# Will this change to a Trainium2 kernel pass its check?

The kernel runs 3 model parts in a row (commandr, nemotron, minicpmd) on the 8 cores of one Trainium2 chip. It is written with Tile and Bass and kept as a source tree under src/, which a build step joins into one file. The check builds it, runs it in the instruction-level simulator with the race detector on, and compares the outputs with a reference. The source before the change passes.

## The change

~~~diff
--- a/src/commandr/plan.py
+++ b/src/commandr/plan.py
@@ -22,8 +22,8 @@
     "c_mixT": (3072, "c_ff0", "n_att"),
     "c_hidT": (5376, "c_ff0", "n_att"),
     "c_part": (2048, "c_out0", "n_att", 5),
-    "c_xown": (1024, "c_ff0", "n_gap", 3),
-    "c_d": (1024, "c_out0", "n_gap", 3),
+    "c_xown": (1024, "c_ff0", "n_gap2", 3),
+    "c_d": (1024, "c_out0", "n_gap2", 3),
     "c_land": (2048, "c_ff6", "hand", 6),
     "y0": (1024, "c_out0", "end", 3),
 }
--- a/src/common/rows.py
+++ b/src/common/rows.py
@@ -38,14 +38,14 @@
         out.append((xh[0:n], n))
     return out
 def flip_rows(pg, out, rows):
-    nc, f, at, place, moves = pg.nc, pg.bank("r_flip", [P, 1024], BF), 0, 0, []
+    nc, place, moves = pg.nc, 0, []
     for x, n in rows:
-        chunks, each = x.shape[1], n // 8
+        f, chunks, each = pg.bank("r_flip", [P, 1024], BF), x.shape[1], n // 8
         for c in range(chunks):
-            nc.tensor.transpose(out=f[:, at + n * c : at + n * (c + 1)], in_=x[:, c, :], identity=pg.const["ident"][0:n, 0:n])
-        src = f[:, at : at + n * chunks].rearrange("p (c i q) -> p c q i", c=chunks, q=8)
+            nc.tensor.transpose(out=f[:, n * c : n * (c + 1)], in_=x[:, c, :], identity=pg.const["ident"][0:n, 0:n])
+        src = f[:, 0 : n * chunks].rearrange("p (c i q) -> p c q i", c=chunks, q=8)
         moves.append((out[:, :, place : place + each].rearrange("p (c q) i -> p c q i", q=8), src))
-        at, place = at + n * chunks, place + each
+        place += each
     for copy, (dst, src) in zip((nc.vector.tensor_copy, nc.scalar.copy), moves):
         copy(out=dst, in_=src)
 
--- a/src/common/tokens.py
+++ b/src/common/tokens.py
@@ -10,12 +10,6 @@
             for token in range(first + r * each, first + (r + 1) * each):
                 table[r, token % P, token // P] = 1.0
     return table
-def pick_table():
-    table = np.zeros((CORES, 8, 32), np.float32)
-    for r in range(CORES):
-        for i in range(8):
-            table[r, i, 8 * (i % 4) + r] = 1.0
-    return table
 def load_table(pg, name, table):
     from_core = pg.nc.inline_tensor(table, name=name)
     out = pg.sb(name, list(table.shape[1:]), F32)
--- a/src/minicpmd/latents.py
+++ b/src/minicpmd/latents.py
@@ -5,21 +5,20 @@
     rows = pg.kept["m_rot"] = pg.sb("m_rot", [P, ST, MINE, R])
     src = pg.ins["minicpmd_rot_past"]
     pg.stream.fill("m_rot", rows, [(rows[:, :, b, :], src[b].rearrange("(p s) c -> p s c", p=P)) for b in range(MINE)])
-def flip_pair(pg, pair, busy=0):
+def flip_pair(pg, pair):
     nc, ident, latT = pg.nc, pg.const["ident"][:], pg.sb(f"m_latT{pair}", [P, 2, 2, ST * P])
     pg.kept["m_latT", pair] = latT
     for i in range(2):
         (lat,) = pg.stream.take(f"m.lat{2 * pair + i}")
         for half in range(2):
             for s0 in range(0, ST, 8):
-                f = pg.bank(f"l_flip{pair}", [P, 1024], BF)
+                f = pg.bank("l_flip", [P, 1024], BF)
                 for s in range(8):
                     nc.tensor.transpose(out=f[:, P * s : P * (s + 1)], in_=lat[:, s0 + s, P * half : P * (half + 1)], identity=ident)
-                copy, busy = nc.scalar.copy if busy > 0 else pg.evac.copy, busy - 1
-                copy(out=latT[:, i, half, P * s0 : P * (s0 + 8)], in_=f[:])
+                pg.evac.copy(out=latT[:, i, half, P * s0 : P * (s0 + 8)], in_=f[:])
                 yield 8 * FLIP_NS
     pg.kept["latents done"] = pair
-def first(pg):
+def flips(pg):
     while "n_gap" not in pg.kept:
         yield None
     yield from flip_pair(pg, 0)
@@ -27,20 +26,18 @@
     rotT, ukT = pg.sb("m_rotT", [P, ST * P]), pg.sb("m_ukT", [NOPE, HEADS, C])
     pg.kept["m_T"] = (rotT, ukT)
     for s0 in range(0, ST, 8):
-        f = pg.bank("l_flip0", [P, 1024], BF)
+        f = pg.bank("l_flip", [P, 1024], BF)
         for s in range(8):
             nc.tensor.transpose(out=f[:, P * s : P * (s + 1)], in_=rows[:, s0 + s].rearrange("p b r -> p (b r)"), identity=ident)
         pg.evac.copy(out=rotT[:, P * s0 : P * (s0 + 8)], in_=f[:])
         yield 8 * FLIP_NS
     for half in range(2):
-        f = pg.bank("l_flip0", [P, 1024], BF)
+        f = pg.bank("l_flip", [P, 1024], BF)
         for h in range(HEADS):
             nc.tensor.transpose(out=f[0:NOPE, P * h : P * (h + 1)], in_=uk[:, half, NOPE * h : NOPE * (h + 1)], identity=ident)
         pg.evac.copy(out=ukT[:, :, P * half : P * (half + 1)], in_=f[0:NOPE, 0 : P * HEADS].rearrange("p (h c) -> p h c", c=P))
         yield 5 * FLIP_NS
+    yield from flip_pair(pg, 1)
     pg.kept["latents begun"] = True
-def second(pg):
-    while "m_q" not in pg.kept:
-        yield None
-    yield from flip_pair(pg, 1, 5)
+    yield 1
 
--- a/src/minicpmd/layer.py
+++ b/src/minicpmd/layer.py
@@ -11,24 +11,21 @@
 def run(pg, meeting, first, y, begun, between, stored):
     nc, g_a, g_m = pg.nc, pg.const["minicpmd_g_a"], pg.const["minicpmd_g_m"]
     pg.stage("m_in")
-    pg.stream.hold(meeting.gather((y[:], first, "R i n -> S (R i) n", {})))
-    third, got, mixT, every = meet(pg)
-    pg.spare.fill(19000, warm=False)
-    down = newtok.project(pg, first, g_a)
-    pg.spare.fill(2000)
+    pieces = [(y[:, 1024 * c : 1024 * (c + 1)], first[:, c, :], "R (g i) f -> S (R i) (g f)", dict(i=MINE)) for c in range(3)]
+    pg.stream.hold(meeting.gather(*pieces))
+    pg.spare.fill(5000, warm=False)
     pg.spare.until(lambda: "y1 parts" in pg.kept)
     nc.sync.dma_start(out=pg.outs[1][0:B, :], in_=y[:], cond=pg.pid == 0)
     h = pg.sb("m_h", [P, KT, B])
     entry.flip_gain(pg, h[:], y[:, 0:D], g_a)
     pg.stage("m_q")
-    pg.kept["m_q"] = True
+    third, got, mixT, every = meet(pg)
     acc = query.project(pg, h)
     scale = entry.spread_scale(pg, entry.row_scale(pg, y[:, 0:D], D, EPS))
     rotT, ukT = pg.kept["m_T"]
     send = query.to_latents(pg, acc, scale, ukT, pg.kept["m_turn"])
     query.scatter(pg, third, got, send)
-    lat, key, lat_row = newtok.finish(pg, down)
-    pg.spare.fill(8000)
+    lat, key, lat_row = newtok.finish(pg, newtok.project(pg, first, g_a))
     new_T = newtok.flip(pg, lat, key)
     q_lat, q_rot = query.arrive(pg, got)
     pg.stage("m_att0")
--- a/src/minicpmd/newtok.py
+++ b/src/minicpmd/newtok.py
@@ -1,11 +1,31 @@
-from src.common.base import ALU, BF, F32, P
+from src.common.base import ACTF, ALU, BF, F32, P
+from src.common.rsqrt import rsqrt
 from src.minicpmd.config import C, D, EPS, KT, MINE, R
-from src.minicpmd.entry import flip_gain, row_scale
+from src.minicpmd.entry import one, row_scale
+WIDE = 256
+def columns(pg, first, gain):
+    nc, f, hm = pg.nc, pg.bank("m_flip", [P, 1024], BF), pg.sb("m_hm", [P, KT, MINE])
+    for c in range(3):
+        for h in range(2):
+            at, groups = 16 * (2 * c + h), 4 if c < 2 else 2
+            nc.tensor.transpose(out=f[:, at : at + 16], in_=first[:, c, P * h : P * (h + 1)], identity=pg.const["ident"][0:16, 0:16])
+            ks = slice(8 * c, 8 * c + 2 * groups)
+            by = gain[:, ks].rearrange("p (g h) -> p g h", h=2)[:, :, h].unsqueeze(2).to_broadcast([P, groups, MINE])
+            out = hm[:, ks, :].rearrange("p (g h) i -> p g h i", h=2)[:, :, h, :]
+            nc.vector.tensor_tensor(out=out, in0=f[:, at : at + MINE * groups].rearrange("p (g i) -> p g i", i=MINE), in1=by, op=ALU.mult)
+    return hm
+def own_scale(pg, first):
+    nc, sums, sq = pg.nc, pg.sb("m_own_sums", [16, 2], F32), pg.sb("m_own_sq", [16, 2 * WIDE])
+    for n, rows, chunks in ((0, 16, slice(0, 2)), (1, 8, slice(2, 3))):
+        src = first[0:rows, chunks, :].rearrange("p c f -> p (c f)")
+        nc.scalar.activation(out=sq[0:rows, 0 : src.shape[1]], in_=src, func=ACTF.Square, accum_out=sums[0:rows, n : n + 1])
+    acc, scale = pg.bank("m_acc"), one(pg, MINE)
+    for n, rows in ((0, 16), (1, 8)):
+        nc.tensor.matmul(out=acc[0:MINE, 0:1], lhsT=pg.const["m_own"][0:rows, :], rhs=sums[0:rows, n : n + 1], start=n == 0, stop=n == 1)
+    rsqrt(pg, scale[:], acc[0:MINE, 0:1], EPS, 1.0 / D)
+    return scale
 def project(pg, first, gain):
-    nc, hm = pg.nc, pg.sb("m_hm", [P, KT, MINE])
-    flip_gain(pg, hm[:], first[:, 0:D], gain)
-    scale = row_scale(pg, first[:, 0:D], D, EPS)
-    (w,) = pg.stream.take("m.kv")
+    nc, hm, scale, (w,) = pg.nc, columns(pg, first, gain), own_scale(pg, first), pg.stream.take("m.kv")
     acc = pg.bank("m_acc")
     for k in range(KT):
         nc.tensor.matmul(out=acc[0:MINE, 0 : C + R], lhsT=hm[:, k, :], rhs=w[:, k, :], start=k == 0, stop=k == KT - 1)
--- a/src/minicpmd/plan.py
+++ b/src/minicpmd/plan.py
@@ -3,7 +3,7 @@
 BUFFERS = {
     "m_rot": (4096, "c_out1", "n_gap"),
     "m_latT0": (16384, "n_gap", "m_att0"),
-    "m_latT1": (16384, "m_q", "m_att1"),
+    "m_latT1": (16384, "n_gap2", "m_att1"),
     "m_rotT": (4096, "n_gap", "m_att1"),
     "m_ukT": (2560, "n_gap", "m_q"),
     "m_row": (64, "c_norm", "c_ff0", 2),
@@ -11,18 +11,20 @@
     "m_swap": (256, "c_qkv", "c_ff0"),
     "m_turn_part": (128, "c_qkv", "c_ff0"),
     "m_turn": (64, "c_qkv", "m_q"),
-    "m_angles": (32, "c_norm", "m_in", 2),
-    "m_gain_c": (512, "c_norm", "m_in"),
-    "m_y": (6144, "n_down", "m_mix"),
-    "m_warm": (16, "m_in", "m_in", 2),
+    "m_angles": (32, "c_norm", "m_q", 2),
+    "m_gain_c": (512, "c_norm", "m_q"),
+    "m_y": (6144, "n_gap2", "m_mix"),
+    "m_warm": (16, "m_q", "m_q", 2),
     "m_sq": (5120, "m_in", "m_q"),
     "m_sq2": (5120, "m_mix", "m_down"),
     "m_one": (4, "m_in", "m_gu", 12),
     "m_diag": (128, "m_in", "m_gu"),
     "m_scale": (128, "m_in", "m_gu", 2),
     "m_h": (1280, "m_in", "m_gu", 2),
-    "m_hm": (160, "m_in", "m_q"),
-    "m_down": (1152, "m_in", "m_q"),
+    "m_hm": (160, "m_q", "m_q"),
+    "m_own_sums": (8, "m_q", "m_q"),
+    "m_own_sq": (1024, "m_q", "m_q"),
+    "m_down": (1152, "m_q", "m_q"),
     "m_new": (512, "m_in", "m_q"),
     "m_key": (256, "m_in", "m_q"),
     "m_key_t": (64, "m_in", "m_q", 2),
@@ -30,7 +32,7 @@
     "m_new_row": (2048, "m_in", "m_att1"),
     "m_q": (320, "m_in", "m_q"),
     "m_send": (2880, "m_q", "m_q"),
-    "m_got": (2304, "m_in", "m_q"),
+    "m_got": (2304, "m_q", "m_q"),
     "m_q_lat": (1024, "m_in", "m_att1"),
     "m_q_rot": (512, "m_in", "m_att1"),
     "m_extra": (8, "m_att0", "m_att1", 2),
@@ -40,11 +42,11 @@
     "m_key_new": (256, "m_att0", "m_att1", 2),
     "m_ctxT": (752, "m_att0", "m_mix"),
     "m_mix": (1280, "m_att1", "m_mix"),
-    "m_mixT": (5120, "m_in", "m_mix"),
+    "m_mixT": (5120, "m_q", "m_mix"),
     "m_y_own": (640, "m_att1", "m_mix"),
     "m_left": (1280, "m_att1", "m_mix"),
     "m_x2_own": (640, "m_mix", "m_down"),
-    "m_x2": (5120, "m_in", "end"),
+    "m_x2": (5120, "m_q", "end"),
     "m_gu": (896, "m_gu", "m_gu", 2),
     "m_glu_t": (768, "m_gu", "m_gu", 2),
     "m_glu_a": (768, "m_gu", "m_gu", 2),
@@ -54,8 +56,7 @@
     "m_all": (10240, "m_down", "end"),
 }
 BANKS = {
-    "l_flip0": (4, 5),
-    "l_flip1": (6, 7),
+    "l_flip": (4, 5),
     "m_flip": (0, 7),
     "m_acc": (2, 3, 4, 5),
     "m_scores": (2, 3, 4, 5),
@@ -71,8 +72,8 @@
 def loads(ins):
     q, kv, o, gate, up, down = (ins[f"minicpmd_w_{n}"] for n in ("q", "kv", "o", "gate", "up", "down"))
     uv = ins["minicpmd_w_uv"].rearrange("(k p) h e -> p k (h e)", p=128)
-    out = [("m.kv", [k_tiles(kv, 0, KT, 0, C + R)], "m_in"), ("m.q", [k_tiles(q, 0, KT, 0, q.shape[1])], "m_q")]
-    out += cache(ins, (2, 3)) + [("m.uv", [uv], "m_mix"), ("m.o", [k_tiles(o, 0, KT, 0, OUT)], "m_mix")]
+    out = [("m.q", [k_tiles(q, 0, KT, 0, q.shape[1])], "m_q"), ("m.kv", [k_tiles(kv, 0, KT, 0, C + R)], "m_q")]
+    out += [("m.uv", [uv], "m_mix"), ("m.o", [k_tiles(o, 0, KT, 0, OUT)], "m_mix")]
     for i, (n0, n1) in enumerate(((0, 384), (384, FF))):
         out += [(f"m.{n}{i}", [k_tiles(w, 0, KT, n0, n1)], "m_gu") for n, w in (("gate", gate), ("up", up))]
     full = FF // 128
--- a/src/minicpmd/tables.py
+++ b/src/minicpmd/tables.py
@@ -1,4 +1,4 @@
-from src.common.base import ALU, BF, F32
+from src.common.base import ALU, BF, F32, X
 from src.common.consts import half_swap
 from src.minicpmd.config import C, MINE, NOPE, R
 HALF = R // 2
@@ -28,4 +28,6 @@
     nc.vector.tensor_scalar(out=part, in0=swap, scalar1=cols[1], scalar2=None, op0=ALU.mult)
     nc.vector.scalar_tensor_tensor(out=turn, in0=eye, scalar=cols[0], in1=part, op0=ALU.mult, op1=ALU.add)
     pg.kept["m_turn"] = turn
+    own = pg.const["m_own"] = pg.sb("m_own", [16, MINE], F32)
+    nc.vector.reduce_sum(out=own[:], in_=pg.const["ident_f"][0:16, 0:16].rearrange("p (g i) -> p i g", i=MINE), axis=X)
 
--- a/src/nemotron/down.py
+++ b/src/nemotron/down.py
@@ -1,40 +1,55 @@
-from src.common.base import ALU, P
+from src.common.base import ALU, P, X
 from src.nemotron.config import CHUNK, CHUNKS, FIRST, FT
 from src.nemotron.out import ROWS
 MATMUL_NS = 265
+def pickers(pg):
+    nc, ident, one, landed = pg.nc, pg.const["ident"], pg.sb("n_pick", [FIRST, 2, 4, 4]), pg.sb("n_pick_land", [P, 16])
+    nc.gpsimd.tensor_copy(out=one[:], in_=ident[0:FIRST, 0:FIRST].rearrange("p (i g h) -> p h g i", g=4, h=2))
+    with nc.allow_low_precision("zeros and ones"):
+        nc.vector.reduce_sum(out=landed[:], in_=ident[:].rearrange("p (r m) -> p m r", m=16), axis=X)
+    pg.const["n_pick"], pg.const["n_pick_land"] = one, landed
+def meet(pg, also):
+    land, warm = pg.sb("n_first_land", [P, CHUNKS * 256]), [pg.sb("n_warm2", [8, 8]) for _ in range(2)]
+    pg.nc.vector.memset(warm[0][:], 0.0)
+    return pg.exchange.scatter((warm[1][:], warm[0][:], "R S f -> S R f", {}), also=[land[:], *also], sends=2 + len(also)), land
 def residual(pg, x1):
-    nc, hi, lo, both = pg.nc, pg.sb("n_hi", [FIRST, CHUNKS, P]), pg.sb("n_lo", [FIRST, CHUNKS, P]), pg.sb("n_hl", [8, 8, CHUNKS, P])
+    nc, hi, lo = pg.nc, pg.sb("n_hi", [FIRST, CHUNKS, P]), pg.sb("n_lo", [FIRST, CHUNKS, P])
     nc.vector.tensor_copy(out=hi[:], in_=x1[0:FIRST])
     nc.vector.tensor_tensor(out=lo[:], in0=x1[0:FIRST], in1=hi[:], op=ALU.subtract)
-    for half, src in enumerate((hi, lo)):
-        for i in range(4):
-            row = 4 * half + i
-            nc.gpsimd.dma_start(out=both[row : row + 1].rearrange("p q c f -> p q (c f)"), in_=src[8 * i : 8 * i + 8].rearrange("p c f -> p (c f)"))
-    return both
-def first(pg, hidT, both, y1, also):
+    return hi, lo
+def first(pg, hidT, halves, meeting, land):
     nc, acc = pg.nc, pg.bank("n_first", (P, CHUNKS + 1, 256))
-    w = [pg.stream.take(f"n.down{c}")[0] for c in range(CHUNKS)]
-    for k in range(FT + 1):
-        for c in range(CHUNKS):
+    for c in range(CHUNKS):
+        (w,) = pg.stream.take(f"n.down{c}")
+        for k in range(FT):
             for g in range(4):
-                out = acc[32 * g : 32 * (g + 1), c, :]
-                if k < FT:
-                    nc.tensor.matmul(out=out, lhsT=hidT[:, k, 0:FIRST], rhs=w[c][:, k, 256 * g : 256 * (g + 1)], start=k == 0 and c != 1, stop=False, skip_group_check=True)
-                else:
-                    nc.tensor.matmul(out=out, lhsT=pg.const["pick"][:], rhs=both[:, 2 * g : 2 * g + 2, c, :], start=False, stop=True, skip_group_check=True)
-    part = pg.sb("n_first", [P, CHUNKS, 256])
-    for cs in (slice(0, 2), slice(2, 3)):
+                right = w[:, k, 256 * g : 256 * (g + 1)]
+                nc.tensor.matmul(out=acc[32 * g : 32 * (g + 1), c, :], lhsT=hidT[:, k, 0:FIRST], rhs=right, start=k == 0 and c != 1, stop=k == FT - 1, skip_group_check=True)
+    part, pairs = pg.sb("n_first", [P, CHUNKS, 256]), (slice(0, 2), slice(2, 3))
+    for cs in pairs:
         pg.evac.copy(out=part[:, cs, :], in_=acc[:, cs, :])
-    items = [(y1[:, c, :], part[:, c, :], "R (g i S) f -> S i (g f)", dict(g=4, i=4)) for c in range(CHUNKS)]
-    return pg.exchange.reduce(*items, also=also, sends=1 + len(also))
+    meeting.scatter((land[:], part[:].rearrange("p c f -> p (c f)"), "R (g S i) n -> S (R g i) n", dict(g=4, i=4)))
+    sums, rows = pg.bank("n_sums", (P, CHUNKS + 1, 256))[0:16], pg.sb("y1_first", [16, CHUNKS, 256])
+    for cs in pairs:
+        for h in range(2):
+            for n, half in enumerate(halves):
+                left = pg.const["n_pick"][:, h].rearrange("p g i -> p (g i)")
+                nc.tensor.matmul(out=sums[:, cs, P * h : P * (h + 1)], lhsT=left, rhs=half[:, cs, :], start=h == n == 0, stop=False, skip_group_check=True)
+    pg.spare.fill(4500)
+    for cs in pairs:
+        flat = land[:, 256 * cs.start : 256 * cs.stop]
+        nc.tensor.matmul(out=sums[:, cs, :].rearrange("p c f -> p (c f)"), lhsT=pg.const["n_pick_land"][:], rhs=flat, start=False, stop=True, skip_group_check=True)
+    nc.vector.tensor_copy(out=rows[:, 0:2, :], in_=sums[:, 0:2, :])
+    nc.scalar.copy(out=rows[:, 2, :], in_=sums[:, 2, :])
+    return rows
 def rest(pg):
     while "n_hidT" not in pg.kept:
         yield None
     hidT, _, _ = pg.kept["n_hidT"]
     nc, w = pg.nc, [pg.stream.take(f"n.down{c}")[0] for c in range(CHUNKS)]
-    d, items = [pg.sb("n_d", [P, CHUNKS, P]) for _ in range(2)], []
+    d, items, smalls = [pg.sb("n_d", [P, CHUNKS, P]) for _ in range(2)], [], pg.sb("n_small", [FIRST * CHUNKS, CHUNK])
     for c in range(CHUNKS):
-        part, small = pg.sb("n_rest", [P, CHUNK]), pg.sb("n_small", [FIRST, CHUNK])
+        part, small = pg.sb("n_rest", [P, CHUNK]), smalls[FIRST * c : FIRST * (c + 1)]
         for n0 in range(0, CHUNK, 512):
             acc = pg.bank("rest_acc")
             for k in range(FT):
@@ -56,8 +71,10 @@
         items += [
             (d[0][32:P, c, :], part[0:96, :], ROWS, dict(i=12, q=8)),
             (d[1][0:32, c, :], part[96:P, :], ROWS, dict(i=4, q=8)),
-            (d[1][32:64, c, :], small[:], ROWS, dict(i=4, q=8)),
+            (d[1][32:64, c, :], small, ROWS, dict(i=4, q=8)),
         ]
+        if c < CHUNKS - 1:
+            pg.stage(f"m_in{c + 1}")
         yield MATMUL_NS * FT // 2
     pg.kept["n_rest"] = (d, items)
     pg.kept["y1 parts"] = True
--- a/src/nemotron/layer.py
+++ b/src/nemotron/layer.py
@@ -51,8 +51,9 @@
     sums, hT = Fold(pg, "n_land", CHUNKS, False), hidden(pg)
     meeting = out.meet(pg, sums, [hT[:]])
     heads(pg, qk, v, mixT)
+    pg.stage("n_wo")
     out.project(pg, mixT, sums, meeting)
-    pg.stage("n_wo")
+    pg.stage("n_gap")
     pg.kept["n_gap"] = True
     x1 = [pg.sb("n_x1", [P, CHUNKS, P], F32) for _ in range(2)]
     def add():
@@ -61,17 +62,17 @@
         for b, (x, n) in enumerate(rows):
             nc.vector.tensor_tensor(out=x1[b][0:n], in0=sums.sums(b), in1=x, op=ALU.add)
     spread(pg, meeting, [(x1[0][:], P), (x1[1][0:64], 64)], "m", hT, (2500, 900, 1800, 9000), add)
-    pg.stage("n_gap")
+    pg.stage("n_gap2")
+    meeting, land = down.meet(pg, also())
     pg.spare.until(lambda: "latents begun" in pg.kept)
-    both = down.residual(pg, x1[0])
+    halves = down.residual(pg, x1[0])
     left()
     between()
     hidT = pg.sb("n_hidT", [P, FT, T])
     ffn.up(pg, hT, hidT)
     pg.stage("n_down")
     y1 = [pg.sb("y1", [P, CHUNKS, P]) for _ in range(2)]
-    first = pg.sb("y1_first", [4, CHUNKS, 1024])
-    meeting = down.first(pg, hidT, both, first[:], also())
     pg.kept["n_hidT"] = (hidT, x1, y1)
-    return y1, first[:].rearrange("p c f -> p (c f)"), meeting
+    first = down.first(pg, hidT, halves, meeting, land)
+    return y1, first, meeting
 
--- a/src/nemotron/plan.py
+++ b/src/nemotron/plan.py
@@ -11,7 +11,7 @@
     "n_mask0": (256, "c_qkv", "n_att"),
     "n_mask1": (128, "c_qkv", "n_att"),
     "n_swap": (256, "c_qkv", "n_qkv"),
-    "n_h_own": (1152, "hand", "n_gap", 2),
+    "n_h_own": (1152, "hand", "n_gap2", 2),
     "n_hT": (9216, "c_ff6", "n_up2"),
     "n_raw": (1920, "n_qkv", "n_att"),
     "n_qk": (1536, "n_qkv", "n_att"),
@@ -22,26 +22,28 @@
     "n_warm": (16, "n_att", "n_att", 2),
     "n_land": (2048, "n_att", "n_gap", 6),
     "n_x1": (1536, "n_wo", "m_mix", 2),
-    "n_hi": (768, "n_gap", "n_down"),
-    "n_lo": (768, "n_gap", "n_down"),
-    "n_hl": (6144, "n_gap", "n_down"),
+    "n_warm2": (16, "n_gap2", "n_gap2", 2),
+    "n_hi": (768, "n_gap2", "n_down"),
+    "n_lo": (768, "n_gap2", "n_down"),
+    "n_first_land": (1536, "n_gap2", "n_down"),
     "n_pos": (768, "n_up0", "n_up2", 3),
-    "n_hidT": (3456, "n_up0", "m_in"),
+    "n_hidT": (3456, "n_up0", "m_in2"),
     "n_first": (1536, "n_down", "m_in"),
     "n_rest": (2048, "n_down", "m_att0", 3),
-    "n_small": (2048, "n_down", "m_att0", 3),
+    "n_small": (2048, "n_down", "m_att0"),
     "y1": (768, "n_down", "end", 2),
-    "y1_first": (6144, "n_down", "m_in"),
+    "y1_first": (1536, "n_down", "m_q"),
 }
 BANKS = {
     "n_qkv": (4, 5, 6, 7, 0),
     "up_acc": (2, 3, 4, 5),
     "n_first": (0,),
+    "n_sums": (4,),
     "rest_acc": (6, 7),
 }
 def loads(ins):
     q, k, v, o, up, down = (ins[f"nemotron_w_{n}"] for n in ("q", "k", "v", "o", "up", "down"))
     out = [("n.qkv", [k_tiles(w, 0, KT, 0, w.shape[1]) for w in (q, k, v)], "n_qkv"), ("n.o", [k_tiles(o, 0, HEADS, 0, o.shape[1])], "n_wo")]
     out += [(f"n.up{i}", [k_tiles(up, 0, KT, 384 * i, 384 * (i + 1))], f"n_up{i}") for i in range(FF // 384)]
-    return out + [(f"n.down{c}", [k_tiles(down, 0, FF // 128, CHUNK * c, CHUNK * (c + 1))], "m_in") for c in range(CHUNKS)]
+    return out + [(f"n.down{c}", [k_tiles(down, 0, FF // 128, CHUNK * c, CHUNK * (c + 1))], ("m_in", "m_in1", "m_in2")[c]) for c in range(CHUNKS)]
 
--- a/src/plan.py
+++ b/src/plan.py
@@ -5,8 +5,8 @@
 from src.nemotron import plan as nemotron
 STAGES = (
     "c_norm", "c_qkv", *(f"c_ff{j}" for j in range(7)), "c_out0", "c_out1", "c_out2", "hand",
-    "n_qkv", "n_att", "n_wo", "n_gap", "n_up0", "n_up1", "n_up2", "n_down",
-    "m_in", "m_q", "m_att0", "m_att1", "m_mix", "m_gu", "m_down", "end",
+    "n_qkv", "n_att", "n_wo", "n_gap", "n_gap2", "n_up0", "n_up1", "n_up2", "n_down",
+    "m_in", "m_in1", "m_in2", "m_q", "m_att0", "m_att1", "m_mix", "m_gu", "m_down", "end",
 )
 PACES = {"c_norm": 4, "c_ff0": 8, "c_out2": 2, "hand": 1, "n_qkv": 6, "n_wo": 4, "n_up0": 6, "n_down": 2, "m_q": 3, "m_att0": 6, "m_att1": 6, "m_mix": 2, "m_gu": 4}
 ALL = ("c_norm", "end")
@@ -19,12 +19,13 @@
     "ones_f": (512, *ALL),
     "own": (12, *ALL),
     "own32": (64, *ALL),
-    "pick": (64, *ALL),
+    "n_pick": (64, *ALL),
+    "n_pick_land": (32, *ALL),
+    "m_own": (16, *ALL),
     "warm": (16, "c_ff0", "c_out0", 4),
     "fold_pick0": (2048, "c_norm", "n_gap"),
     "fold_pick1": (1024, "c_norm", "n_gap"),
     "fold_f": (64, "c_norm", "c_ff0", 2),
-    "pick_f": (128, *ALL),
     "col_rows0": (256, "c_norm", "c_norm"),
     "columns0": (288, *ALL),
     **{f"rs_{x}": (32, *ALL, 2) for x in ("v", "y", "i", "t", "h")},
@@ -45,10 +46,10 @@
     **nemotron.BUFFERS,
     **minicpmd.BUFFERS,
 }
-BANKS = {"flip": (2, 3), "fold": (6, 7), "warm": (1,), "swap": (2, 3), "scores": (4,), "n_scores": (4, 5), "mix": (1,), "r_acc": (0,), "r_flip": (1,), "m_scores2": (2,), **commandr.BANKS, **nemotron.BANKS, **minicpmd.BANKS}
+BANKS = {"flip": (2, 3), "fold": (6, 7), "warm": (1,), "swap": (2, 3), "scores": (4,), "n_scores": (4, 5), "mix": (1,), "r_acc": (0,), "r_flip": (1, 7), "m_scores2": (2,), **commandr.BANKS, **nemotron.BANKS, **minicpmd.BANKS}
 def loads(ins):
     second = nemotron.loads(ins)
-    return commandr.loads(ins) + second[:2] + minicpmd.early(ins) + second[2:] + minicpmd.loads(ins)
+    return commandr.loads(ins) + second[:2] + minicpmd.early(ins) + second[2:5] + minicpmd.cache(ins, (2, 3)) + second[5:] + minicpmd.loads(ins)
 def memory(ins):
     return Plan(STAGES, BUFFERS, sizes(loads(ins)))
 def vectors(ins):
--- a/src/schedule.py
+++ b/src/schedule.py
@@ -21,9 +21,9 @@
     const["group8"] = consts.group_mean(pg, 8)
     const["ones_f"] = consts.ones(pg)
     const["fold"] = fold.pickers(pg)
-    own, pick = tokens.load_table(pg, "own", tokens.own_table()), tokens.load_table(pg, "pick_f", tokens.pick_table())
-    const["pick"], const["own32"] = pg.sb("pick", [8, 32]), pg.sb("own32", [32, 32])
-    nc.gpsimd.tensor_copy(out=const["pick"][:], in_=pick[:])
+    own = tokens.load_table(pg, "own", tokens.own_table())
+    const["own32"] = pg.sb("own32", [32, 32])
+    nemotron_down.pickers(pg)
     nc.gpsimd.tensor_scalar(out=const["own32"][:], in0=const["ident"][0:32, 0:32], scalar1=own[0:32, 0:1], scalar2=None, op0=mybir.AluOpType.mult)
 class Tables:
     def __init__(self, pg):
@@ -42,7 +42,7 @@
     pg.evac, pg.exchange = Evac(pg.nc), Exchange(tc)
     pg.pid = pg.nc.partition_id()
     pg.pid_slice = lambda n, first=0: bass.ds(pg.pid * n + first, n)
-    pg.spare = Spare(pg, commandr.rest(pg), latents.first(pg), nemotron_down.rest(pg), latents.second(pg))
+    pg.spare = Spare(pg, commandr.rest(pg), latents.flips(pg), nemotron_down.rest(pg))
     engines = {mybir.EngineType.PE, mybir.EngineType.Pool, mybir.EngineType.Activation, mybir.EngineType.DVE}
     with Arena(pg, plan.memory(ins), plan.BANKS) as pg.arena, tc.manual_schedule(engines=engines):
         pg.stream = Stream(pg, plan.loads(ins), plan.PACES)
~~~

## Review

The diff adds stages, moves tile lifetimes and, in src/nemotron/layer.py, starts the second exchange named meeting with down.meet instead of down.first. Where are stages, spare work, exchange waits and holds called, so that the changed order can be followed?

~~~text
$ grep -rnE 'pg\.stage\(|def stage|spare\.(fill|until)|stream\.(hold|take|fill)|exchange\.|class |def (hold|take|fill|until|bank|sb|gather|scatter|reduce|also|spread|meet)\b' src
src/nemotron/down.py:16:    w = [pg.stream.take(f"n.down{c}")[0] for c in range(CHUNKS)]
src/nemotron/down.py:29:    return pg.exchange.reduce(*items, also=also, sends=1 + len(also))
src/nemotron/down.py:34:    nc, w = pg.nc, [pg.stream.take(f"n.down{c}")[0] for c in range(CHUNKS)]
src/nemotron/down.py:66:    pg.exchange.reduce(*pg.kept["n_rest"][1], stream="rest")
src/nemotron/layer.py:16:def spread(pg, meeting, rows, norm, hT, gaps, add):
src/nemotron/layer.py:18:    pg.spare.fill(gaps[0])
src/nemotron/layer.py:22:    pg.spare.fill(gaps[2])
src/nemotron/layer.py:25:    pg.stream.hold(wait)
src/nemotron/layer.py:27:    pg.spare.fill(gaps[3])
src/nemotron/layer.py:39:        pg.spare.fill(1500)
src/nemotron/layer.py:44:    pg.stage("hand")
src/nemotron/layer.py:46:    pg.spare.until(lambda: "y0 parts" in pg.kept)
src/nemotron/layer.py:47:    pg.stage("n_qkv")
src/nemotron/layer.py:50:    pg.stage("n_att")
src/nemotron/layer.py:55:    pg.stage("n_wo")
src/nemotron/layer.py:64:    pg.stage("n_gap")
src/nemotron/layer.py:65:    pg.spare.until(lambda: "latents begun" in pg.kept)
src/nemotron/layer.py:71:    pg.stage("n_down")
src/nemotron/ffn.py:8:            pg.stage(f"n_up{j // 3}")
src/nemotron/ffn.py:9:        (w,) = pg.stream.take(f"n.up{j // 3}")
src/nemotron/qkv.py:5:    nc, (q, kk, vv), waiting = pg.nc, pg.stream.take("n.qkv"), []
src/nemotron/out.py:4:def meet(pg, fold, also):
src/nemotron/out.py:7:    return pg.exchange.scatter((warm[1][:], warm[0][:], "R S f -> S R f", {}), also=[*fold.outs(), *also], sends=CHUNKS + 2)
src/nemotron/out.py:9:    nc, (w,) = pg.nc, pg.stream.take("n.o")
src/nemotron/out.py:21:    pg.stream.hold(wait)
src/schedule.py:28:class Tables:
src/commandr/norm.py:11:            pg.stream.fill(f"c.x{t}_{i}", x, [(x[:].unsqueeze(1), src.unsqueeze(1))])
src/commandr/layer.py:24:    pg.stage("c_norm")
src/commandr/layer.py:34:    pg.stage("c_qkv")
src/commandr/layer.py:37:    pg.stage("c_ff0")
src/commandr/layer.py:44:    pg.exchange.scatter((warm[1][:], warm[0][:], WARM, {}), stream="warm")
src/commandr/layer.py:45:    def meet():
src/commandr/layer.py:48:        pg.kept["c_meet"] = pg.exchange.scatter((warm[3][:], warm[2][:], WARM, {}), also=[*sums.outs(), *also()], sends=len(EARLY) + 2)
src/commandr/layer.py:53:        pg.stage(f"c_out{c}")
src/commandr/ffn.py:10:            pg.stage(f"c_ff{j}")
src/commandr/ffn.py:21:            (w,) = pg.stream.take(f"c.{name}{j // WIDE}")
src/commandr/qkv.py:11:        q, kk, v = pg.stream.take(f"c.qkv{k // GROUP}")
src/commandr/out.py:12:    nc, (o, d), part = pg.nc, pg.stream.take(f"c.out{c}"), pg.sb("c_part", [P, CHUNK])
src/commandr/out.py:26:def reduce(pg, d, c, rows, stream):
src/commandr/out.py:33:    pg.exchange.reduce(*items, stream=stream)
(101 lines in all)
~~~

The 40 lines shown stopped before src/common and src/minicpmd, so the definitions of stage, hold and exchange were not shown. Where under src/common do the classes and the methods for banks, tiles and stream stand?

~~~text
$ grep -rnE '^class |^def |    def ' src/common
src/common/tokens.py:6:def own_table():
src/common/tokens.py:13:def pick_table():
src/common/tokens.py:19:def load_table(pg, name, table):
src/common/rank0.py:6:def mask_to_first(home, rank):
src/common/rank0.py:8:def local_copies(out, src):
src/common/rank0.py:13:def send_in(pg, c, recv, pieces):
src/common/rank0.py:29:def send(pg, pieces, stream):
src/common/base.py:7:class Program:
src/common/base.py:8:    def __init__(self, tc, ins, outs):
src/common/base.py:13:    def stage(self, name):
src/common/base.py:15:    def sb(self, name, shape, dtype=BF):
src/common/base.py:17:    def bank(self, name, shape=(P, 512), dtype=F32):
src/common/arena.py:4:class Plan:
src/common/arena.py:5:    def __init__(self, stages, buffers, loads):
src/common/arena.py:25:    def _gap(self, size, first, last):
src/common/arena.py:32:class Arena:
src/common/arena.py:33:    def __init__(self, pg, plan, banks):
src/common/arena.py:37:    def __enter__(self):
src/common/arena.py:40:    def __exit__(self, *exc):
src/common/arena.py:43:    def _next(self, name, copies):
src/common/arena.py:47:    def sb(self, name, shape, dtype):
src/common/arena.py:50:    def load(self, key, shape, dtype):
src/common/arena.py:52:    def bank(self, name, shape, dtype):
src/common/stream.py:7:def grains(loads):
src/common/stream.py:16:def sizes(loads):
src/common/stream.py:18:class Cut:
src/common/stream.py:19:    def __init__(self):
src/common/stream.py:21:    def add(self, view, tile):
src/common/stream.py:24:    def __getitem__(self, index):
src/common/stream.py:28:class Stream:
src/common/stream.py:29:    def __init__(self, pg, loads, paces):
src/common/stream.py:33:    def hold(self, wait):
src/common/stream.py:35:    def behind(self, instruction):
src/common/stream.py:38:    def enter(self, stage):
src/common/stream.py:47:    def fill(self, key, tile, copies):
src/common/stream.py:69:    def take(self, key):
src/common/stream.py:71:def k_tiles(w, k0, k1, n0, n1):
src/common/rows.py:3:def load_vector(pg, name, vec, chunks):
src/common/rows.py:9:def layer_norm(pg, rows, eps, gain, bias, gap):
src/common/rows.py:40:def flip_rows(pg, out, rows):
(97 lines in all)
~~~

The list puts tile and bank placement in src/common/arena.py lines 4 to 52. The diff changes many lifetimes in the plan.py files. How does Plan give addresses, and what does a BANKS tuple mean?

~~~text
$ cat -n src/common/arena.py | sed -n '1,62p'
1	from concourse import bass
2	LINE, BANK = 32, 2048
3	LIMIT = 206 * 1024
4	class Plan:
5	    def __init__(self, stages, buffers, loads):
6	        self.order, self.placed = {s: i for i, s in enumerate(stages)}, []
7	        self.buffers, self.loads = {}, {}
8	        sized = []
9	        for name, (size, first, last, *copies) in buffers.items():
10	            each, n = -(-size // LINE) * LINE, (copies or [1])[0]
11	            sized.append((each * n, name, each, self.order[first], self.order[last], n))
12	        for total, name, each, first, last, n in sorted(sized, key=lambda b: (b[3] - b[4], -b[0], b[1])):
13	            at = self._gap(total, first, last)
14	            assert at is not None, f"arena: no room for {name}"
15	            self.placed.append((at, total, first, last))
16	            self.buffers[name] = (at, each, n)
17	        begin = 0
18	        for key, size, last, *earliest in loads:
19	            size, last = -(-size // LINE) * LINE, self.order[last]
20	            begin = max([begin, *(self.order[e] for e in earliest)])
21	            begin, at = next(((s, a) for s in range(begin, last + 1) if (a := self._gap(size, s, last)) is not None), (None, None))
22	            assert at is not None, f"arena: no room for load {key}"
23	            self.placed.append((at, size, begin, last))
24	            self.loads[key] = (at, begin)
25	    def _gap(self, size, first, last):
26	        at = 0
27	        for lo, hi in sorted((o, o + n) for o, n, f, l in self.placed if f <= last and first <= l):
28	            if at + size <= lo:
29	                break
30	            at = max(at, hi)
31	        return at if at + size <= LIMIT else None
32	class Arena:
33	    def __init__(self, pg, plan, banks):
34	        self.plan, self.banks, self.turn, self.stage = plan, banks, {}, 0
35	        self.sbuf = pg.tc.tile_pool(name="arena", bufs=1)
36	        self.psum = pg.tc.tile_pool(name="banks", bufs=1, space=bass.MemoryType.PSUM)
37	    def __enter__(self):
38	        self.sb_pool, self.ps_pool = self.sbuf.__enter__(), self.psum.__enter__()
39	        return self
40	    def __exit__(self, *exc):
41	        self.psum.__exit__(*exc)
42	        self.sbuf.__exit__(*exc)
43	    def _next(self, name, copies):
44	        turn = self.turn.get(name, 0)
45	        self.turn[name] = (turn + 1) % copies
46	        return turn
47	    def sb(self, name, shape, dtype):
48	        at, each, copies = self.plan.buffers[name]
49	        return self.sb_pool.tile(list(shape), dtype, name=name, offset=at + each * self._next(name, copies))
50	    def load(self, key, shape, dtype):
51	        return self.sb_pool.tile(list(shape), dtype, name="w", offset=self.plan.loads[key][0])
52	    def bank(self, name, shape, dtype):
53	        firsts = self.banks[name]
54	        return self.ps_pool.tile(list(shape), dtype, name=name, offset=BANK * firsts[self._next(name, len(firsts))])
~~~

arena.py lines 12 to 31 place tiles by stage range, and tile() gives a fixed offset. The diff's old first in down.py split rows as (g i S); the new scatter splits as (g S i), while hidT stays in src/nemotron/ffn.py. Which column order does ffn.up give hidT, and which banks and stages does it use?

~~~text
$ cat -n src/nemotron/ffn.py | sed -n '1,40p'
1	from src.common.base import ACTF, ALU, F32, P
2	from src.common.pipeline import Pipeline
3	from src.nemotron.config import FT, KT, T
4	def up(pg, hT, hidT):
5	    pipe = Pipeline(pg, "n_up")
6	    for j in range(FT):
7	        if j % 3 == 0:
8	            pg.stage(f"n_up{j // 3}")
9	        (w,) = pg.stream.take(f"n.up{j // 3}")
10	        acc, n0, pos = pg.bank("up_acc"), P * (j % 3), pg.sb("n_pos", [P, T], F32)
11	        def evacuate(scalar, vector, done, acc=acc, pos=pos, j=j):
12	            scalar.signal(scalar.after(1).activation(out=pos[:], in_=acc[:, 0:T], func=ACTF.Relu))
13	            src = pos[:].rearrange("p (r i) -> p r i", r=8)
14	            out = hidT[:, j, :].rearrange("p (i r) -> p r i", r=8)
15	            vector.signal(vector.after(other=1).tensor_tensor(out=out, in0=src, in1=src, op=ALU.mult))
16	            done[(scalar.own, 1)] = [acc]
17	            done[(vector.own, 1)] = [pos, hidT]
18	        pairs = ((w[:, k, n0 : n0 + P], hT[:, :, k, :]) for k in range(KT))
19	        pipe.accumulate(acc[:, 0:T], pairs, tiles=[*w.tiles, hT], then=evacuate)
~~~

ffn.py lines 13 and 14 answer it: pos is (r i) and hidT becomes (i r), so hidT column is 8i+r; up_acc and n_pos are used. The new (g S i) reads column 4S+i for core S. Hazards: that mapping, stage lifetimes, collective send counts, banks 4 and 7. From own_table in the tokens.py hunk: which tokens does core r own, and did pick_table agree with column 8i+r?

~~~text
$ cat -n src/common/tokens.py | sed -n '1,24p'
1	import numpy as np
2	from src.common.base import CORES, F32, P
3	RUNS = ((0, 4, 0), (32, 12, 4), (128, 8, 16), (192, 8, 24), (256, 16, 32))
4	PLACES = 24
5	TILE_RUNS = (RUNS[0:2], RUNS[2:4], RUNS[4:5])
6	def own_table():
7	    table = np.zeros((CORES, P, len(TILE_RUNS)), np.float32)
8	    for first, each, _ in RUNS:
9	        for r in range(CORES):
10	            for token in range(first + r * each, first + (r + 1) * each):
11	                table[r, token % P, token // P] = 1.0
12	    return table
13	def pick_table():
14	    table = np.zeros((CORES, 8, 32), np.float32)
15	    for r in range(CORES):
16	        for i in range(8):
17	            table[r, i, 8 * (i % 4) + r] = 1.0
18	    return table
19	def load_table(pg, name, table):
20	    from_core = pg.nc.inline_tensor(table, name=name)
21	    out = pg.sb(name, list(table.shape[1:]), F32)
22	    pg.nc.gpsimd.dma_start(out=out[:], in_=from_core[pg.pid_slice(1), :, :].rearrange("o p t -> (o p) t"))
23	    return out
~~~

The hidT order stands in ffn.py lines 13 and 14. How does the old reduce pattern of src/nemotron/down.py divide hidT columns among cores?

~~~text
$ cat -n src/nemotron/down.py | sed -n '1,76p'
1	from src.common.base import ALU, P
2	from src.nemotron.config import CHUNK, CHUNKS, FIRST, FT
3	from src.nemotron.out import ROWS
4	MATMUL_NS = 265
5	def residual(pg, x1):
6	    nc, hi, lo, both = pg.nc, pg.sb("n_hi", [FIRST, CHUNKS, P]), pg.sb("n_lo", [FIRST, CHUNKS, P]), pg.sb("n_hl", [8, 8, CHUNKS, P])
7	    nc.vector.tensor_copy(out=hi[:], in_=x1[0:FIRST])
8	    nc.vector.tensor_tensor(out=lo[:], in0=x1[0:FIRST], in1=hi[:], op=ALU.subtract)
9	    for half, src in enumerate((hi, lo)):
10	        for i in range(4):
11	            row = 4 * half + i
12	            nc.gpsimd.dma_start(out=both[row : row + 1].rearrange("p q c f -> p q (c f)"), in_=src[8 * i : 8 * i + 8].rearrange("p c f -> p (c f)"))
13	    return both
14	def first(pg, hidT, both, y1, also):
15	    nc, acc = pg.nc, pg.bank("n_first", (P, CHUNKS + 1, 256))
16	    w = [pg.stream.take(f"n.down{c}")[0] for c in range(CHUNKS)]
17	    for k in range(FT + 1):
18	        for c in range(CHUNKS):
19	            for g in range(4):
20	                out = acc[32 * g : 32 * (g + 1), c, :]
21	                if k < FT:
22	                    nc.tensor.matmul(out=out, lhsT=hidT[:, k, 0:FIRST], rhs=w[c][:, k, 256 * g : 256 * (g + 1)], start=k == 0 and c != 1, stop=False, skip_group_check=True)
23	                else:
24	                    nc.tensor.matmul(out=out, lhsT=pg.const["pick"][:], rhs=both[:, 2 * g : 2 * g + 2, c, :], start=False, stop=True, skip_group_check=True)
25	    part = pg.sb("n_first", [P, CHUNKS, 256])
26	    for cs in (slice(0, 2), slice(2, 3)):
27	        pg.evac.copy(out=part[:, cs, :], in_=acc[:, cs, :])
28	    items = [(y1[:, c, :], part[:, c, :], "R (g i S) f -> S i (g f)", dict(g=4, i=4)) for c in range(CHUNKS)]
29	    return pg.exchange.reduce(*items, also=also, sends=1 + len(also))
30	def rest(pg):
31	    while "n_hidT" not in pg.kept:
32	        yield None
33	    hidT, _, _ = pg.kept["n_hidT"]
34	    nc, w = pg.nc, [pg.stream.take(f"n.down{c}")[0] for c in range(CHUNKS)]
35	    d, items = [pg.sb("n_d", [P, CHUNKS, P]) for _ in range(2)], []
36	    for c in range(CHUNKS):
37	        part, small = pg.sb("n_rest", [P, CHUNK]), pg.sb("n_small", [FIRST, CHUNK])
38	        for n0 in range(0, CHUNK, 512):
39	            acc = pg.bank("rest_acc")
40	            for k in range(FT):
41	                right = w[c][:, k, n0 : n0 + 512]
42	                nc.tensor.matmul(out=acc[:], lhsT=hidT[:, k, FIRST : FIRST + P], rhs=right, start=k == 0, stop=k == FT - 1)
43	                if k in (2, 5):
44	                    pg.spare.open = True
45	                    yield MATMUL_NS * 3
46	            pg.spare.open = False
47	            pg.evac.copy(out=part[:, n0 : n0 + 512], in_=acc[:])
48	            yield MATMUL_NS * 3
49	        acc = pg.bank("rest_acc")
50	        for k in range(FT):
51	            for g in range(4):
52	                right = w[c][:, k, 256 * g : 256 * (g + 1)]
53	                nc.tensor.matmul(out=acc[32 * g : 32 * (g + 1), 0:256], lhsT=hidT[:, k, FIRST + P :], rhs=right, start=k == 0, stop=k == FT - 1)
54	        for g in range(4):
55	            pg.evac.copy(out=small[:, 256 * g : 256 * (g + 1)], in_=acc[32 * g : 32 * (g + 1), 0:256])
56	        items += [
57	            (d[0][32:P, c, :], part[0:96, :], ROWS, dict(i=12, q=8)),
58	            (d[1][0:32, c, :], part[96:P, :], ROWS, dict(i=4, q=8)),
59	            (d[1][32:64, c, :], small[:], ROWS, dict(i=4, q=8)),
60	        ]
61	        yield MATMUL_NS * FT // 2
62	    pg.kept["n_rest"] = (d, items)
63	    pg.kept["y1 parts"] = True
64	    yield 1
65	def send_rest(pg):
66	    pg.exchange.reduce(*pg.kept["n_rest"][1], stream="rest")
67	def add_rest(pg):
68	    nc, (_, x1, y1), (d, _) = pg.nc, pg.kept["n_hidT"], pg.kept["n_rest"]
69	    for b, lo, hi in ((0, 32, 64), (0, 64, P), (1, 0, 64)):
70	        nc.vector.tensor_tensor(out=y1[b][lo:hi], in0=x1[b][lo:hi], in1=d[b][lo:hi], op=ALU.add)
~~~

tokens.py lines 13 to 18 and down.py line 28 show old core r taking columns 8i+r; the first run of RUNS (tokens.py line 3) gives core r four consecutive input tokens, a different order from hidT's. down.py imports ROWS from nemotron/out.py. Which order does ROWS give, and which FIRST and FLIP_NS bound the new split and flips?

~~~text
$ grep -rnE '^ROWS|FIRST\b.*=|FLIP_NS =|FLIP_NS, |^FT|CHUNKS.*= |hT\b.*(rearrange|gather)|\.gather\(|\.scatter\(|class Spare|ST\b.* = ' src
src/nemotron/down.py:8:    nc.vector.tensor_tensor(out=lo[:], in0=x1[0:FIRST], in1=hi[:], op=ALU.subtract)
src/nemotron/down.py:22:                    nc.tensor.matmul(out=out, lhsT=hidT[:, k, 0:FIRST], rhs=w[c][:, k, 256 * g : 256 * (g + 1)], start=k == 0 and c != 1, stop=False, skip_group_check=True)
src/nemotron/down.py:42:                nc.tensor.matmul(out=acc[:], lhsT=hidT[:, k, FIRST : FIRST + P], rhs=right, start=k == 0, stop=k == FT - 1)
src/nemotron/down.py:53:                nc.tensor.matmul(out=acc[32 * g : 32 * (g + 1), 0:256], lhsT=hidT[:, k, FIRST + P :], rhs=right, start=k == 0, stop=k == FT - 1)
src/nemotron/config.py:6:CHUNK, CHUNKS = 1024, 3
src/nemotron/config.py:9:FIRST = 32
src/nemotron/layer.py:24:    wait = meeting.gather((hT[:].rearrange("p r k i -> p r (k i)"), own[:].rearrange("p k i -> p (k i)"), "R p f -> S p R f", {}), ns=14000)
src/nemotron/out.py:3:ROWS = "R (i S) (q f) -> S (i q) f"
src/nemotron/out.py:7:    return pg.exchange.scatter((warm[1][:], warm[0][:], "R S f -> S R f", {}), also=[*fold.outs(), *also], sends=CHUNKS + 2)
src/nemotron/out.py:20:        wait = meeting.scatter(*fold.items(c, parts[0], parts[1][0:64]))
src/commandr/config.py:6:CHUNK, CHUNKS = 1024, 4
src/commandr/layer.py:44:    pg.exchange.scatter((warm[1][:], warm[0][:], WARM, {}), stream="warm")
src/commandr/layer.py:48:        pg.kept["c_meet"] = pg.exchange.scatter((warm[3][:], warm[2][:], WARM, {}), also=[*sums.outs(), *also()], sends=len(EARLY) + 2)
src/commandr/out.py:39:    pg.kept["c_meet"].scatter(*fold.items(c, parts[0], parts[1][0:64]))
src/common/spare.py:3:class Spare:
src/common/fold.py:3:ROWS = (P, 64)
src/minicpmd/mix.py:23:    pg.stream.hold(meeting.gather(*items))
src/minicpmd/mix.py:46:    pg.stream.hold(meeting.gather((every[:], own[:], "R p f -> S p R f", {})))
src/minicpmd/query.py:29:    pg.stream.hold(meeting.scatter((got[:], send[:], "R (S b) h x -> S (R h) b x", dict(b=MINE))))
src/minicpmd/latents.py:3:FLIP_NS = 110
src/minicpmd/config.py:5:ST = S // 128
src/minicpmd/layer.py:10:    return pg.exchange.scatter((warm[1][:], warm[0][:], "R S f -> S R f", {}), also=[t[:] for t in to], sends=4, stream="third"), *to
src/minicpmd/layer.py:14:    pg.stream.hold(meeting.gather((y[:], first, "R i n -> S (R i) n", {})))
src/minicpmd/layer.py:29:    query.scatter(pg, third, got, send)
src/minicpmd/tables.py:5:ROWS = slice(NOPE, NOPE + R)
src/shards.py:2:ROWS, COLS = (ALL, None), (None, ALL)
~~~

From the layer.py hunk: hT feeds ffn.up and is filled through spread, and the fills run spare work before n_gap2. How does spread write hT and x1, and what stands between n_gap and n_gap2?

~~~text
$ cat -n src/nemotron/layer.py | sed -n '1,77p'
1	from src.common.attention import attend
2	from src.common.base import ALU, F32, P
3	from src.common.consts import half_swap
4	from src.common.fold import Fold
5	from src.common.rows import flip_rows, layer_norm, load_vector
6	from src.nemotron import down, ffn, out, qkv, tables
7	from src.nemotron.config import BLOCKS, CHUNKS, EPS, FT, HALF, HEADS, KT, SCALE, T
8	from src.common.tokens import PLACES
9	def prepare(pg, rows):
10	    pg.kept["n_turn"] = (*tables.flip(pg, rows), half_swap(pg, "n_swap", pg.const["ident"][:], HALF))
11	    pg.kept["n_masks"] = tables.masks(pg)
12	    for norm in ("a", "m"):
13	        pg.kept["n_norm", norm] = [load_vector(pg, f"n_{v}_{norm}", pg.ins[f"nemotron_{v}_{norm}"], CHUNKS) for v in ("g", "b")]
14	def hidden(pg):
15	    return pg.sb("n_hT", [P, 8, KT, PLACES])
16	def spread(pg, meeting, rows, norm, hT, gaps, add):
17	    own = pg.sb("n_h_own", [P, KT, PLACES])
18	    pg.spare.fill(gaps[0])
19	    pg.evac.spare_vector(True)
20	    add()
21	    xh = layer_norm(pg, rows, EPS, *pg.kept["n_norm", norm], gaps[1])
22	    pg.spare.fill(gaps[2])
23	    flip_rows(pg, own, xh)
24	    wait = meeting.gather((hT[:].rearrange("p r k i -> p r (k i)"), own[:].rearrange("p k i -> p (k i)"), "R p f -> S p R f", {}), ns=14000)
25	    pg.stream.hold(wait)
26	    pg.evac.spare_vector(False)
27	    pg.spare.fill(gaps[3])
28	    pg.spare.settle()
29	def heads(pg, qk, v, mixT):
30	    masks = pg.kept["n_masks"]
31	    def at(b):
32	        return slice(*BLOCKS[b])
33	    def put(b, group, acc):
34	        pg.evac.copy(out=mixT[:, group[0] : group[-1] + 1, at(b)], in_=acc)
35	    for _ in attend(
36	        pg, (tuple(range(HEADS)),), [hi - lo for lo, hi in BLOCKS], SCALE,
37	        lambda h, b: qk[:, h, at(b)], lambda b: qk[:, HEADS, at(b)], lambda b: v[b], lambda b: masks[b], put, "n_scores", lambda b: (128, 256)[b],
38	    ):
39	        pg.spare.fill(1500)
40	        pg.spare.settle()
41	def run(pg, meeting, y0, hT, entered, left, between, also):
42	    nc = pg.nc
43	    rows = [(y0[0][:, 0:CHUNKS, :], P), (y0[1][0:64, 0:CHUNKS, :], 64)]
44	    pg.stage("hand")
45	    spread(pg, meeting, rows, "a", hT, (6000, 1500, 3000, 10500), entered)
46	    pg.spare.until(lambda: "y0 parts" in pg.kept)
47	    pg.stage("n_qkv")
48	    mixT = pg.sb("n_mixT", [P, HEADS, T])
49	    qk, v = qkv.project(pg, hT, *pg.kept["n_turn"])
50	    pg.stage("n_att")
51	    sums, hT = Fold(pg, "n_land", CHUNKS, False), hidden(pg)
52	    meeting = out.meet(pg, sums, [hT[:]])
53	    heads(pg, qk, v, mixT)
54	    out.project(pg, mixT, sums, meeting)
55	    pg.stage("n_wo")
56	    pg.kept["n_gap"] = True
57	    x1 = [pg.sb("n_x1", [P, CHUNKS, P], F32) for _ in range(2)]
58	    def add():
59	        for c in range(1, CHUNKS):
60	            sums.add(c)
61	        for b, (x, n) in enumerate(rows):
62	            nc.vector.tensor_tensor(out=x1[b][0:n], in0=sums.sums(b), in1=x, op=ALU.add)
63	    spread(pg, meeting, [(x1[0][:], P), (x1[1][0:64], 64)], "m", hT, (2500, 900, 1800, 9000), add)
64	    pg.stage("n_gap")
65	    pg.spare.until(lambda: "latents begun" in pg.kept)
66	    both = down.residual(pg, x1[0])
67	    left()
68	    between()
69	    hidT = pg.sb("n_hidT", [P, FT, T])
70	    ffn.up(pg, hT, hidT)
71	    pg.stage("n_down")
72	    y1 = [pg.sb("y1", [P, CHUNKS, P]) for _ in range(2)]
73	    first = pg.sb("y1_first", [4, CHUNKS, 1024])
74	    meeting = down.first(pg, hidT, both, first[:], also())
75	    pg.kept["n_hidT"] = (hidT, x1, y1)
76	    return y1, first[:].rearrange("p c f -> p (c f)"), meeting
~~~

out.py line 3 gives ROWS as (i S), layer.py line 24 gathers hT by sender r, so column 8i+r is confirmed; FLIP_NS is 110, and the fill times passed at layer.py line 63 come to 14200 ns. Following stream.take in latents.py and pg.stage in rest: what do enter, hold and take do when a consumer or generator runs ahead of a stage?

~~~text
$ cat -n src/common/stream.py | sed -n '1,74p'
1	from concourse import mybir
2	from src.common.base import BF, P
3	SEMS = 24
4	PIECE = 4096
5	GRAIN = 8192
6	AFTER = mybir.DependencyInfo(mybir.DependencyClass.Sync, mybir.DependencyReason.DATA)
7	def grains(loads):
8	    out = []
9	    for key, parts, *stages in loads:
10	        for n, src in enumerate(parts):
11	            _, a, b = src.shape
12	            step = max(1, GRAIN // (2 * b))
13	            step = -(-a // -(-a // step))
14	            out += [(key, n, i, src[:, i : min(a, i + step), :], *stages) for i in range(0, a, step)]
15	    return out
16	def sizes(loads):
17	    return [((key, n, i), 2 * src.shape[1] * src.shape[2], *stages) for key, n, i, src, *stages in grains(loads)]
18	class Cut:
19	    def __init__(self):
20	        self.grains, self.tiles = [], []
21	    def add(self, view, tile):
22	        self.grains += [(view, i) for i in range(view.shape[1])]
23	        self.tiles.append(tile)
24	    def __getitem__(self, index):
25	        rows, a, cols = index
26	        view, i = self.grains[a]
27	        return view[rows, i, cols]
28	class Stream:
29	    def __init__(self, pg, loads, paces):
30	        self.pg, self.queue, self.paces, self.depth = pg, grains(loads), paces, 8
31	        self.sems = [pg.tc.alloc_semaphore(f"stream{i}") for i in range(SEMS)]
32	        self.views, self.sections, self.gate, self.count = {}, [], None, 0
33	    def hold(self, wait):
34	        self.gate = wait
35	    def behind(self, instruction):
36	        if self.gate is not None:
37	            self.pg.tc.add_manual_dep(instruction, self.gate.ins.name, AFTER, reason="keeps clear of an exchange")
38	    def enter(self, stage):
39	        plan = self.pg.arena.plan
40	        self.depth = self.paces.get(stage, self.depth)
41	        while self.queue and plan.loads[self.queue[0][:3]][1] <= plan.order[stage]:
42	            key, n, i, src, *_ = self.queue.pop(0)
43	            p, a, b = src.shape
44	            tile = self.pg.arena.load((key, n, i), [P, a, b], BF)
45	            self.fill(f"{key}_{n}_{i}", tile, [(tile[0:p], src)])
46	            self.views.setdefault((key, n), Cut()).add(tile[0:p], tile)
47	    def fill(self, key, tile, copies):
48	        pieces = []
49	        for view, src in copies:
50	            _, a, b = src.shape
51	            step = max(1, PIECE // (2 * b))
52	            pieces += [(view[:, i : min(a, i + step), :], src[:, i : min(a, i + step), :]) for i in range(0, a, step)]
53	        tc, nc, made = self.pg.tc, self.pg.nc, self.sections
54	        sems = [self.sems[(self.count + i) % SEMS] for i in range(len(pieces))]
55	        self.count += len(pieces)
56	        with tc.tile_critical(name=f"load_{key}".replace(".", "_"), done={(sem, 16): [tile] for sem in sems}) as section:
57	            for i, (view, src) in enumerate(pieces):
58	                if i >= self.depth:
59	                    nc.sync.wait_ge(sems[i - self.depth], 16)
60	                nc.sync.dma_start(out=view, in_=src).then_inc(sems[i], 16)
61	        ahead = 0
62	        for earlier, size in reversed(made):
63	            if ahead >= PIECE * (self.depth - 1):
64	                tc.add_manual_dep(section, earlier.name, AFTER, reason="bytes in flight")
65	                break
66	            ahead += size
67	        self.behind(section)
68	        made.append((section, sum(2 * v.shape[1] * v.shape[2] for v, _ in copies)))
69	    def take(self, key):
70	        return [part for (k, _), part in self.views.items() if k == key]
71	def k_tiles(w, k0, k1, n0, n1):
72	    return w[P * k0 : P * k1, n0:n1].rearrange("(k p) n -> p k n", p=P)
~~~

The search put class Spare at src/common/spare.py line 3, and the diff shortens the generator list and adds a pg.stage call to rest. How does fill choose and stop generators, and can rest enter m_in1 before m_in?

~~~text
$ cat -n src/common/spare.py | sed -n '1,60p'
1	from src.common.base import P
2	WARM_NS, BATCH = 85, 12
3	class Spare:
4	    def __init__(self, pg, *works):
5	        self.pg, self.works, self.open = pg, list(works), False
6	    def step(self):
7	        while self.works:
8	            try:
9	                return next(self.works[0])
10	            except StopIteration:
11	                self.works.pop(0)
12	        return None
13	    def warm(self, ns):
14	        ident = self.pg.const["ident"][:]
15	        for _ in range(int(ns / (WARM_NS * BATCH))):
16	            acc = self.pg.bank("warm")
17	            for _ in range(BATCH):
18	                self.pg.nc.tensor.matmul(out=acc[:, 0:P], lhsT=ident, rhs=ident, start=True, stop=True)
19	    def fill(self, ns, warm=True):
20	        while ns > 0:
21	            took = self.step()
22	            if took is None:
23	                return self.warm(ns) if warm else None
24	            ns -= took
25	    def settle(self):
26	        while self.open:
27	            self.step()
28	    def until(self, ready):
29	        while not ready():
30	            assert self.step() is not None or ready(), "spare: nothing left that could help"
~~~

The diff's meet in down.py passes sends=2+len(also), and down.first calls meeting.scatter later. Where are the sends count, the also list and the pieces pattern of scatter and gather turned into semaphore waits and copies?

~~~text
$ grep -rnE 'sends|also|class (Exchange|Meeting)|def (scatter|gather|reduce|hold)|wait_ge|inc|rearrange_pattern|einops' src/common
src/common/rank0.py:28:            c.wait_inc(recv, count, acquire=[whole for _, _, whole in pieces])
src/common/stream.py:33:    def hold(self, wait):
src/common/stream.py:59:                    nc.sync.wait_ge(sems[i - self.depth], 16)
src/common/stream.py:60:                nc.sync.dma_start(out=view, in_=src).then_inc(sems[i], 16)
src/common/exchange.py:5:class Meeting:
src/common/exchange.py:11:            total += self.c.remote_dma_broadcast_einops(out, src, remote_sem=recv, sizes=sizes, **{form: pattern}, **({"op": ALU.add} if pulls else {}))
src/common/exchange.py:12:        return self.c.wait_inc(recv, total, acquire=[i[0] for i in items], acquire_for_writing=[i[1] for i in items] if pulls else [], expected_ns=ns)
src/common/exchange.py:13:    def gather(self, *items, ns=EXPECTED):
src/common/exchange.py:15:    def scatter(self, *items):
src/common/exchange.py:17:class Exchange:
src/common/exchange.py:20:    def _start(self, form, items, also, sends, stream):
src/common/exchange.py:21:        outs, pulled = [*(i[0] for i in items), *also], [i[1] for i in items] if form == "reduce" else []
src/common/exchange.py:22:        with self.tc.collective(replica_groups=GROUPS, shared_outs=outs, shared_ins=pulled, sems=max(self.slots, sends), stream=stream) as c:
src/common/exchange.py:26:    def reduce(self, *items, also=(), sends=1, stream="main"):
src/common/exchange.py:27:        return self._start("reduce", items, also, sends, stream)
src/common/exchange.py:28:    def scatter(self, *items, also=(), sends=1, stream="main"):
src/common/exchange.py:29:        return self._start("rearrange", items, also, sends, stream)
src/common/pipeline.py:12:            mm.then_inc(pe, 1)
src/common/pipeline.py:21:            self.engine.wait_ge(self.pe, accumulated)
src/common/pipeline.py:23:            self.engine.wait_ge(self.other, other)
src/common/pipeline.py:25:            self.engine.wait_ge(self.own, own)
src/common/pipeline.py:28:        instruction.then_inc(self.own, 1)
~~~

stream.py lines 38 to 46 issue loads by stage and line 69 ignores stage; spare.py lines 19 to 24 stop fill(4500) at the sixth 795 ns yield, before m_in1, if rest starts fresh. The search put the scatter and gather code in src/common/exchange.py lines 5 to 29. Do scatter's pattern and count reach the hardware copies unaltered, with waits for n_first_land?

~~~text
$ cat -n src/common/exchange.py | sed -n '1,32p'
1	from src.common.base import ALU, CORES
2	GROUPS = [list(range(CORES))]
3	EXPECTED = 8000
4	SLOTS = 16
5	class Meeting:
6	    def __init__(self, c):
7	        self.c, self.sems = c, list(c.sems)
8	    def _send(self, form, items, ns=EXPECTED):
9	        recv, total, pulls = self.sems.pop(0), 0, form == "reduce"
10	        for out, src, pattern, sizes in items:
11	            total += self.c.remote_dma_broadcast_einops(out, src, remote_sem=recv, sizes=sizes, **{form: pattern}, **({"op": ALU.add} if pulls else {}))
12	        return self.c.wait_inc(recv, total, acquire=[i[0] for i in items], acquire_for_writing=[i[1] for i in items] if pulls else [], expected_ns=ns)
13	    def gather(self, *items, ns=EXPECTED):
14	        return self._send("repeat", items, ns)
15	    def scatter(self, *items):
16	        return self._send("rearrange", items)
17	class Exchange:
18	    def __init__(self, tc):
19	        self.tc, self.slots = tc, SLOTS
20	    def _start(self, form, items, also, sends, stream):
21	        outs, pulled = [*(i[0] for i in items), *also], [i[1] for i in items] if form == "reduce" else []
22	        with self.tc.collective(replica_groups=GROUPS, shared_outs=outs, shared_ins=pulled, sems=max(self.slots, sends), stream=stream) as c:
23	            m, self.slots = Meeting(c), 0
24	            m._send(form, items)
25	        return m
26	    def reduce(self, *items, also=(), sends=1, stream="main"):
27	        return self._start("reduce", items, also, sends, stream)
28	    def scatter(self, *items, also=(), sends=1, stream="main"):
29	        return self._start("rearrange", items, also, sends, stream)
~~~

exchange.py lines 8 to 16 answer it: each send pops one semaphore, sums its own items, acquires its outputs and passes the pattern unaltered. The main hazard is settled as wrong: hidT column is 8i+S, but the new scatter hands core S column 4S+i. Whether m.lat2 is issued before an early take, and the byte plan, stay open. Which result does the check give?

## Verdict

1. The change replaces the reduce in down.first by a scatter into n_first_land and a pick matmul, moves MiniCPM work to m_q and splits stages.
2. Row order. ffn.py lines 13 and 14 turn (r i) into (i r); layer.py line 24 fills r by sender. Column 8i+S is therefore core S's token i. ROWS in out.py line 3, the old down.py line 28 and pick_table all use that order.
3. The new pattern "R (g S i) n -> S (R g i) n" with i=4 gives core S column 4S+i. Core 1, i=0 receives column 4, which is core 4's token 0. n_pick adds core S's own residual x1 at i to it. The consecutive order of RUNS (tokens.py line 3) belongs to the input tokens, not to hidT. The sum mixes two tokens, so wrong values are likely.
4. Semaphores. exchange.py lines 9 to 12 give each send its own semaphore and count and acquire n_first_land; sends grows by one for the extra scatter. No fault was found.
5. Stages. fill(4500) stops at the sixth 795 ns yield of rest (spare.py lines 19 to 24, down.py lines 45 and 48), likely before m_in1.
6. Open: the byte plan, and flip_pair 1 taking m.lat2 before n_gap2, because the fill times at layer.py line 63 come to 14200 ns against 9900 ns of earlier flips. These weigh less than step 3.

Forecast: wrong values.

## The check

~~~text
tile_stack_commandr_nemotron_minicpmd.py: 49 modules, 1912 lines
Relative error of output 0 in the simulator: 4.562e-03
Relative error of output 1 in the simulator: 2.874e-01
Relative error of output 2 in the simulator: 6.041e-01
E   AssertionError: relative error 2.874375e-01 > 2e-2 in output 1
E   assert 0.287437504652853 < 0.02
1 failed
~~~

## Finding the cause

The check confirms wrong values: outputs 1 and 2 fail with 2.874e-01 and 6.041e-01 while output 0 passes. From down.py's scatter hunk, the pattern hands core S column 4S+i. Which line of src now carries that pattern, and does any other send use the (g S i) order?

~~~text
$ grep -rnE 'g S i|g i S|i S\)|n_pick_land|n_pick"' src
src/nemotron/down.py:6:    nc, ident, one, landed = pg.nc, pg.const["ident"], pg.sb("n_pick", [FIRST, 2, 4, 4]), pg.sb("n_pick_land", [P, 16])
src/nemotron/down.py:10:    pg.const["n_pick"], pg.const["n_pick_land"] = one, landed
src/nemotron/down.py:31:    meeting.scatter((land[:], part[:].rearrange("p c f -> p (c f)"), "R (g S i) n -> S (R g i) n", dict(g=4, i=4)))
src/nemotron/down.py:36:                left = pg.const["n_pick"][:, h].rearrange("p g i -> p (g i)")
src/nemotron/down.py:41:        nc.tensor.matmul(out=sums[:, cs, :].rearrange("p c f -> p (c f)"), lhsT=pg.const["n_pick_land"][:], rhs=flat, start=False, stop=True, skip_group_check=True)
src/nemotron/out.py:3:ROWS = "R (i S) (q f) -> S (i q) f"
src/common/fold.py:26:        self.pg, self.pattern = pg, "R (S i) n -> S (R i) n" if natural else "R (i S) n -> S (R i) n"
src/minicpmd/ffn.py:43:    m = pg.exchange.reduce((rows[:], part[:], "R (g S i) f -> S (g i) f", dict(g=4, i=MINE)), also=[every[:]], sends=2)
src/plan.py:22:    "n_pick": (64, *ALL),
src/plan.py:23:    "n_pick_land": (32, *ALL),
~~~

The grep shows the pattern at down.py line 31; minicpmd/ffn.py line 43 also has (g S i), in its own reduce, and fold.py line 26 names both orders, with "R (i S) n -> S (R i) n" for the one that is not natural. Does giving line 31 the order of hidT bring outputs 1 and 2 within tolerance?

The assertion names output 1 with relative error 2.874e-01; output 2 is off by 6.041e-01 and output 0 is right at 4.562e-03. In nemotron/ffn.py lines 13 and 14, hidT is written as (i r), so among its first 32 columns core S's token i is column 8i+S. down.first multiplies those columns into partitions 32g+8i+S of part. The scatter of the change, down.py line 31, splits these partitions as (g S i) and so sends 32g+4S+i to core S: core 1 with i=0 receives column 4, core 4's token 0. The n_pick matmul adds core S's own residual to it, so the first rows mix two tokens and then feed the MiniCPM layer. The old reduce used (g i S).

~~~diff
--- a/src/nemotron/down.py
+++ b/src/nemotron/down.py
@@ -28,7 +28,7 @@
     part, pairs = pg.sb("n_first", [P, CHUNKS, 256]), (slice(0, 2), slice(2, 3))
     for cs in pairs:
         pg.evac.copy(out=part[:, cs, :], in_=acc[:, cs, :])
-    meeting.scatter((land[:], part[:].rearrange("p c f -> p (c f)"), "R (g S i) n -> S (R g i) n", dict(g=4, i=4)))
+    meeting.scatter((land[:], part[:].rearrange("p c f -> p (c f)"), "R (g i S) n -> S (R g i) n", dict(g=4, i=4)))
     sums, rows = pg.bank("n_sums", (P, CHUNKS + 1, 256))[0:16], pg.sb("y1_first", [16, CHUNKS, 256])
     for cs in pairs:
         for h in range(2):
~~~

The check likely passes: each core then receives columns 8i+S, the landing partition stays 16R+4g+i as n_pick_land expects, and bytes, counts and waits stay the same. Outputs 1 and 2 should likely fall below 2e-2, and output 0 should stay near 4.562e-03.

~~~text
tile_stack_commandr_nemotron_minicpmd.py: 49 modules, 1912 lines
Relative error of output 0 in the simulator: 4.562e-03
Relative error of output 1 in the simulator: 7.403e-03
Relative error of output 2 in the simulator: 8.498e-03
1 passed
~~~

## Why

In src/nemotron/ffn.py, lines 13 and 14 write hidT in the order (i r), so among its first 32 columns core S's token i is column 8i+S. The changed scatter into n_first_land, src/nemotron/down.py line 31, split the rows of part as (g S i) and sent core S column 4S+i; the n_pick matmul added core S's own residual. So core 1 at i=0 got core 4's token 0. The check gave relative errors of 2.874e-01 in output 1 and 6.041e-01 in output 2. Changing that pattern to (g i S), and nothing else, brought them to 7.403e-03 and 8.498e-03, which isolates the mechanism. To carry away: for the rows of part made from the first 32 hidT columns, the split (g i S), which the old reduce also used, held, while (g S i) failed.

Read before the verdict: src/common/arena.py:1-62, src/nemotron/ffn.py:1-40, src/common/tokens.py:1-24, src/nemotron/down.py:1-76, src/nemotron/layer.py:1-77, src/common/stream.py:1-74, src/common/spare.py:1-60, src/common/exchange.py:1-32.
